# Will this change to a Trainium2 kernel pass its check?

The kernel runs 3 model parts in a row (electra, cnx2, lstm) on the 8 cores of one Trainium2 chip. It is written with Tile and Bass and kept as a source tree under src/, which a build step joins into one file. The check builds it, runs it in the instruction-level simulator with the race detector on, and compares the outputs with a reference. The source before the change passes.

## The change

~~~diff
--- a/src/common/views.py
+++ b/src/common/views.py
@@ -8,4 +8,7 @@
 def repeat(ap, count):
     dims = [list(d) for d in ap.ap]
     return bass.AP(ap.tensor, ap.offset, [dims[0], [0, count], *dims[1:]])
+def edges(ap, halo):
+    part, k, n = (list(d) for d in ap.ap)
+    return bass.AP(ap.tensor, ap.offset, [part, k, [n[0] * (n[1] - halo), 2], [n[0], halo]])
 
--- a/src/electra/layer.py
+++ b/src/electra/layer.py
@@ -1,4 +1,5 @@
 from src.cnx2 import prepare as cnx2
+from src.common.pe import spin
 from src.electra import attend, ffn, leave, loads, qkv, rows
 from src.lstm import prepare as lstm
 def run(env, s, small, behind_mix, by_pool):
@@ -18,4 +19,5 @@
     leave.turn(env, s, marks)
     cnx2.cols(env, s, 1, (2, 0))
     lstm.initial(env, s, (2, 1))
+    spin(env, s, (3, 1), 1)
 
--- a/src/electra/leave.py
+++ b/src/electra/leave.py
@@ -1,9 +1,11 @@
 from concourse import mybir
 from concourse.alu_op_type import AluOpType as Op
 from src.common.exchange import Mail
-from src.common.pe import spin, transpose
-from src.electra.config import A_ROWS, B_ROWS, HALO, KEEP, WIN
+from src.common.pe import transpose
+from src.common.views import edges, repeat, spread
+from src.electra.config import A_ROWS, B_ROWS, D, HALO, KEEP, WIN
 Act = mybir.ActivationFunctionType
+QUARTER = D // 4
 def turn(env, s, marks):
     nc, a, ident, col, pe, act, dve, xb = env.nc, env.arena, env.arena["ident"], env.arena["col_a"], s.pe, s.act, s.dve, env.arena["c_xb"]
     for k in range(4):
@@ -11,7 +13,6 @@
         ps = s.take(bank)[:, 0:WIN]
         dve.hold(nc.tensor, marks[k])
         m = pe(transpose(env, ps, a["e_nx"][0:WIN, 128 * k:128 * k + 128], ident[0:WIN, 0:WIN]))
-        spin(env, s, (3, 1), 0 if k < 3 else 3)
         if k % 2:
             pe.hold(nc.scalar, m)
             s.give(bank, act, act(nc.scalar.activation(xb[:, k, :], ps, Act.Identity, bias=col[:, 12 + k:13 + k], scale=col[:, 8 + k:9 + k])))
@@ -21,9 +22,8 @@
     act.hold(nc.vector, act.n)
     dve.hold(nc.vector, dve.n)
     s.need(nc.vector, "edge")
-    for i, edge in enumerate((slice(0, HALO), slice(WIN - HALO, WIN))):
-        dve(nc.vector.tensor_scalar(out=xb[:, 0:4, edge], in0=xb[:, 0:4, edge], scalar1=a["edge"][:, i:i + 1], scalar2=None, op0=Op.mult))
-    s.note("c_xb", (dve, dve.n))
+    rim, mask = edges(xb[:, 0:4, :], HALO), repeat(spread(a["edge"][:], HALO), 4)
+    s.note("c_xb", (dve, dve(nc.vector.tensor_tensor(out=rim, in0=rim, in1=mask, op=Op.mult))))
     s.done(pe, pe.n, "e_nx")
     s.done(act, act.n, "col_a")
     s.done(dve, dve.n, "col_a")
@@ -32,14 +32,13 @@
         self.env, self.mail, self.i = env, Mail(env, "e_y0"), 0
     def quarter(self, s):
         i, self.i = self.i, self.i + 1
-        a, cols = self.env.arena, slice(128 * i, 128 * i + 128)
+        a, cols = self.env.arena, slice(QUARTER * i, QUARTER * i + QUARTER)
         s.need(self.env.nc.gpsimd, "e_y0")
-        self.mail.send(self.env, a["e_y0all"][:, :, cols], a["e_y0"][:, cols], "repeat", "R p f -> S p R f", shared=True)
-        if i == 3:
-            self.mail.close(s, ["e_y0all"], ["e_y0"])
-def store(env):
-    nc, a, y = env.nc, env.arena, env.outs[0]
-    al = a["e_y0all"]
+        m = self.mail.send(self.env, a[f"e_y0all{i}"][:], a["e_y0"][:, cols], "repeat", "R p f -> S p R f", shared=True)
+        s.done(self.mail.arrived, m, f"e_y0all{i}")
+        s.done(self.mail.sent, self.mail.sent.n, "e_y0")
+def store(env, i):
+    nc, al, y = env.nc, env.arena[f"e_y0all{i}"], env.outs[0][:, QUARTER * i:QUARTER * i + QUARTER]
     nc.sync.dma_start(out=y[256:640, :].rearrange("(r p) d -> p r d", p=B_ROWS), in_=al[HALO:HALO + B_ROWS, :, :])
     nc.sync.dma_start(out=y[0:256, :].rearrange("(r p) d -> p r d", p=A_ROWS), in_=al[WIN:KEEP, :, :])
 
--- a/src/electra/plan.py
+++ b/src/electra/plan.py
@@ -23,5 +23,5 @@
 ]
 ROWS = [("e_rows", (1, 6, D), BF16)]
 KEPT = [("e_y0", (KEEP, D), BF16)]
-SHARED = [("e_y0all", (KEEP, HEADS, D), BF16)]
+SHARED = [(f"e_y0all{i}", (KEEP, HEADS, D // 4), BF16) for i in range(4)]
 
--- a/src/lstm/layer.py
+++ b/src/lstm/layer.py
@@ -10,7 +10,7 @@
 from src.lstm.recur import Recurrence
 Act = mybir.ActivationFunctionType
 FILL = {
-    0: "spin 3", 1: "rows 0, columns, spin 4", 2: "rows 1, rows 2, bias, gain 0 6, spin 1", 3: "sums 0 6, gain 6 12, spin 3", 4: "0.project, spin 2, 0.flip",
+    0: "spin 3", 1: "rows 0, columns, spin 4", 2: "rows 1, bias, gain 0 6, spin 2", 3: "sums 0 6, gain 6 12, rows 2, spin 1", 4: "0.project, spin 2, 0.flip",
     5: "sums 6 12, spin 2", 6: "0.up 0 6, spin 2", 7: "0.up 6 12, spin 2", 8: "0.turn, 1.project, spin 1, 1.flip", 9: "0.down 0 1", 10: "0.down 2, 1.up 0 5",
     11: "1.up 5 12",
 }
@@ -18,7 +18,7 @@
 TAIL = """2.keep 11, 2.project, spin 1, 2.flip, 2.share_x 0, 2.share_x 1, 1.turn, 0.total, sqrt, 1.down 0 1 2, after x1_2, 1.share_parts, 0.share_out,
     2.up 0 6, 2.up 6 12, 2.finish, 2.share_parts, 1.total, after precv2, 1.share_out, spin 9, 2.total, 2.share_out"""
 RESIDUAL = {2: 0, 5: 1, 7: 2}
-STORES = {5: "e_y0all", 10: "l_y1r"}
+STORES = {**{4 + i: f"e_y0all{i}" for i in range(4)}, **{8 + t: f"l_y1r{t}" for t in range(3)}}
 class Stages:
     def __init__(self, env, s, posts, y0):
         self.env, self.s, self.posts, self.share = env, s, posts, y0
@@ -39,7 +39,7 @@
     def gain(self, a, b):
         prepare.mlp_gain(self.env, self.s, range(a, b))
     def sums(self, a, b):
-        prepare.mlp_sums(self.env, self.s, range(a, b), (2, 1))
+        prepare.mlp_sums(self.env, self.s, range(a, b), (3, 0))
     def sqrt(self):
         tables.warm(self.env, self.s, Act.Sqrt)
     def y0(self):
--- a/src/lstm/plan.py
+++ b/src/lstm/plan.py
@@ -21,6 +21,6 @@
     ("l_psend", (128, 2, H), BF16), ("l_precv", (128, 3, 8, UNITS), BF16),
     ("l_own", (128, 2, UNITS), BF16), ("l_diag", (128, 128), BF16),
 ]
-STORED = [("l_y1r", (128, 3, 768), BF16)]
+STORED = [(f"l_y1r{t}", (128, 768), BF16) for t in range(3)]
 SHARED = [(f"l_out{g}", (128, 8, UNITS), BF16) for g in range(3)]
 
--- a/src/lstm/post.py
+++ b/src/lstm/post.py
@@ -22,7 +22,7 @@
     def residual(self):
         a, g, r, row = self.a, self.g, self.r, BATCH * self.steps[0]
         rows = slice(row % 128, row % 128 + r)
-        src = a["l_y1r"][rows, row // 128, bass.ds(self.env.pid["pool"] % 4 * UNITS, UNITS)]
+        src = a[f"l_y1r{row // 128}"][rows, bass.ds(self.env.pid["pool"] % 4 * UNITS, UNITS)]
         self.s.need(self.nc.gpsimd, f"l_y1r{row // 128}")
         self.before("xo_made", self.nc.gpsimd, 2)
         if rows.start:
--- a/src/lstm/rows.py
+++ b/src/lstm/rows.py
@@ -22,11 +22,11 @@
         for k in range(3):
             mm = transpose(env, ps[:, 128 * k:128 * k + 128], a["y1t"][:, 3 * h + k, 128 * t:128 * t + 128], a["ident"][:])
         s.pe.hold(nc.scalar, s.pe(mm))
-        c = s.act(nc.scalar.activation(a["l_y1r"][:, t, 384 * h:384 * h + 384], ps[:, 0:384], Act.Copy))
+        c = s.act(nc.scalar.activation(a[f"l_y1r{t}"][:, 384 * h:384 * h + 384], ps[:, 0:384], Act.Copy))
         s.give((2, h), s.act, c)
     s.note(f"l_y1r{t}", (s.act, c))
     s.done(s.pe, s.pe.n, "y1t", "ident")
-    s.done(s.act, c, "l_y1r")
-def store(env):
-    env.nc.sync.dma_start(out=env.outs[1].rearrange("(t p) c -> p t c", p=128), in_=env.arena["l_y1r"][:])
+    s.done(s.act, c, f"l_y1r{t}")
+def store(env, t):
+    env.nc.sync.dma_start(out=env.outs[1][128 * t:128 * t + 128, :].rearrange("p (n c) -> p n c", c=256), in_=env.arena[f"l_y1r{t}"][:].rearrange("p (n c) -> p n c", c=256))
 
--- a/src/schedule.py
+++ b/src/schedule.py
@@ -34,12 +34,14 @@
                     lambda i: ((lloads.state(env), cloads.small(env, 1)), ())[i])
         pauses = [w0[1:] + thin("sp", 14, 22), w1[0:1] + w_in[1:3], w1[1:] + w_in[3:5] + thin("sp", 30, 32), w_in[5:6] + thin("sp", 22, 30), w_in[6:8] + up[0:3], []]
         cnx2.run(env, s, pauses, {p: lambda banks, g=g: lprepare.join(env, s, g, banks) for g, p in enumerate((2, 3, 4, 5))})
-        posts = lstm.run(env, s, [up[3:5], lloads.mlp_small(env) + up[5:6], up[6:8], wo[0:4], wo[4:8], md[0:1], [], md[1:3], md[3:5], md[5:6]])
+        posts = lstm.run(env, s, [up[3:5], lloads.mlp_small(env) + up[5:6], up[6:8], wo[0:4], wo[4:8], *([m] for m in md)])
         banks = [b[:] for b in env.arena.banks]
         for line in (s.pe, s.act, s.dve):
             s.done(line, line.n, *banks)
-    leave.store(env)
-    lrows.store(env)
+    for i in range(4):
+        leave.store(env, i)
+    for t in range(3):
+        lrows.store(env, t)
     for p in posts:
         p.store()
 
~~~

## Review

The diff splits e_y0all and l_y1r into several tiles and renames the marks that stores and done calls use. Question: where does src/ still name e_y0all, l_y1r, STORES, STORED, SHARED, share.quarter, or the store functions?

~~~text
$ grep -rnE 'e_y0|l_y1r|STORES|STORED|SHARED|KEPT|quarter|\.store\(|def store' src
src/electra/plan.py:25:KEPT = [("e_y0", (KEEP, D), BF16)]
src/electra/plan.py:26:SHARED = [("e_y0all", (KEEP, HEADS, D), BF16)]
src/electra/leave.py:32:        self.env, self.mail, self.i = env, Mail(env, "e_y0"), 0
src/electra/leave.py:33:    def quarter(self, s):
src/electra/leave.py:36:        s.need(self.env.nc.gpsimd, "e_y0")
src/electra/leave.py:37:        self.mail.send(self.env, a["e_y0all"][:, :, cols], a["e_y0"][:, cols], "repeat", "R p f -> S p R f", shared=True)
src/electra/leave.py:39:            self.mail.close(s, ["e_y0all"], ["e_y0"])
src/electra/leave.py:40:def store(env):
src/electra/leave.py:42:    al = a["e_y0all"]
src/electra/ffn.py:66:    m = pool(nc.gpsimd.tensor_tensor(out=a["e_y0"][:], in0=a["e_nx"][:], in1=vec[:, 1, :], op=Op.mult))
src/electra/ffn.py:68:    s.note("e_y0", (pool, pool(nc.gpsimd.tensor_tensor(out=a["e_y0"][:], in0=a["e_y0"][:], in1=vec[:, 2, :], op=Op.add))))
src/electra/ffn.py:72:    s.done(pool, pool.n, "e_vec", "e_bias", "e_x1", "e_nx", "e_y0")
src/cnx2/plan.py:7:SHARED = [("c_xb", (128, KT, WIN), BF16)]
src/cnx2/plan.py:17:KEPT = [("c_y1", (128, 2, HK * OWN), BF16), ("y1all", (128, 2, 8, HK * OWN), BF16), ("y1t", (128, KT, POS), BF16)]
src/schedule.py:41:    leave.store(env)
src/schedule.py:42:    lrows.store(env)
src/schedule.py:44:        p.store()
src/common/map.py:7:    small = a.stack(0, constants.PLAN + cnx2.CONSTS + cnx2.SHARED + lstm.CONSTS)
src/common/map.py:10:    kept = a.stack(weights, electra.KEPT + cnx2.MAIL + cnx2.KEPT)
src/common/map.py:17:    assert a.stack(cweights, lstm.RECUR + lstm.STORED) <= TOTAL
src/common/map.py:18:    for t in electra.SHARED + lstm.SHARED:
src/lstm/layer.py:21:STORES = {5: "e_y0all", 10: "l_y1r"}
src/lstm/layer.py:46:        self.share.quarter(self.s)
src/lstm/layer.py:58:        if i in STORES:
src/lstm/layer.py:60:            s.done(stores[-1], stores[-1].n, STORES[i])
src/lstm/rows.py:25:        c = s.act(nc.scalar.activation(a["l_y1r"][:, t, 384 * h:384 * h + 384], ps[:, 0:384], Act.Copy))
src/lstm/rows.py:27:    s.note(f"l_y1r{t}", (s.act, c))
src/lstm/rows.py:29:    s.done(s.act, c, "l_y1r")
src/lstm/rows.py:30:def store(env):
src/lstm/rows.py:31:    env.nc.sync.dma_start(out=env.outs[1].rearrange("(t p) c -> p t c", p=128), in_=env.arena["l_y1r"][:])
src/lstm/plan.py:24:STORED = [("l_y1r", (128, 3, 768), BF16)]
src/lstm/plan.py:25:SHARED = [(f"l_out{g}", (128, 8, UNITS), BF16) for g in range(3)]
src/lstm/post.py:25:        src = a["l_y1r"][rows, row // 128, bass.ds(self.env.pid["pool"] % 4 * UNITS, UNITS)]
src/lstm/post.py:26:        self.s.need(self.nc.gpsimd, f"l_y1r{row // 128}")
src/lstm/post.py:203:    def store(self):
~~~

The grep listed the uses: src/lstm/layer.py lines 21 and 58 to 60 define and use STORES, and line 46 calls share.quarter. Question: how does layer.py order stores, quarters, fillers and posts?

~~~text
$ cat -n src/lstm/layer.py | sed -n '1,75p'
1	from concourse import mybir
2	from src.common import tables
3	from src.common.exchange import Mail
4	from src.common.pe import linger, spin
5	from src.electra import leave
6	from src.lstm import prepare, rows
7	from src.lstm.config import STEPS, TILES
8	from src.lstm.last import Last
9	from src.lstm.post import Post
10	from src.lstm.recur import Recurrence
11	Act = mybir.ActivationFunctionType
12	FILL = {
13	    0: "spin 3", 1: "rows 0, columns, spin 4", 2: "rows 1, rows 2, bias, gain 0 6, spin 1", 3: "sums 0 6, gain 6 12, spin 3", 4: "0.project, spin 2, 0.flip",
14	    5: "sums 6 12, spin 2", 6: "0.up 0 6, spin 2", 7: "0.up 6 12, spin 2", 8: "0.turn, 1.project, spin 1, 1.flip", 9: "0.down 0 1", 10: "0.down 2, 1.up 0 5",
15	    11: "1.up 5 12",
16	}
17	LEE = {1: "y0", 2: "y0", 3: "y0", 4: "y0", 5: "0.share_x 0", 6: "0.share_x 1", 9: "1.share_x 0", 10: "1.share_x 1", 11: "0.share_parts"}
18	TAIL = """2.keep 11, 2.project, spin 1, 2.flip, 2.share_x 0, 2.share_x 1, 1.turn, 0.total, sqrt, 1.down 0 1 2, after x1_2, 1.share_parts, 0.share_out,
19	    2.up 0 6, 2.up 6 12, 2.finish, 2.share_parts, 1.total, after precv2, 1.share_out, spin 9, 2.total, 2.share_out"""
20	RESIDUAL = {2: 0, 5: 1, 7: 2}
21	STORES = {5: "e_y0all", 10: "l_y1r"}
22	class Stages:
23	    def __init__(self, env, s, posts, y0):
24	        self.env, self.s, self.posts, self.share = env, s, posts, y0
25	    def __call__(self, names):
26	        for name, *args in (n.split() for n in names.split(",") if n.strip()):
27	            tile, _, what = name.rpartition(".")
28	            getattr(self.posts[int(tile)] if tile else self, what)(*(int(x) if x.isdigit() else x for x in args))
29	    def after(self, name):
30	        self.s.need(self.env.nc.gpsimd, name)
31	    def spin(self, n):
32	        spin(self.env, self.s, (1, 0), n)
33	    def rows(self, t):
34	        rows.turn(self.env, self.s, t)
35	    def columns(self):
36	        prepare.mlp_columns(self.env, self.s)
37	    def bias(self):
38	        prepare.mlp_bias(self.env, self.s)
39	    def gain(self, a, b):
40	        prepare.mlp_gain(self.env, self.s, range(a, b))
41	    def sums(self, a, b):
42	        prepare.mlp_sums(self.env, self.s, range(a, b), (2, 1))
43	    def sqrt(self):
44	        tables.warm(self.env, self.s, Act.Sqrt)
45	    def y0(self):
46	        self.share.quarter(self.s)
47	def run(env, s, loads):
48	    mails = {n: Mail(env, f"l_{n}") for n in ("x00", "x01", "x10", "x11", "p0", "p1", "p2", "o0", "o1", "o2")}
49	    posts = [(Last if g == 2 else Post)(env, s, g, steps, [mails[f"x{g % 2}{h}"] for h in range(2)], mails[f"p{g}"], mails[f"o{g}"]) for g, steps in enumerate(TILES)]
50	    rec, y0 = Recurrence(env, s), leave.Share(env)
51	    stages, stores = Stages(env, s, posts, y0), []
52	    env.stream.issue(s, loads[0], gate=s.board["y1_sent"][0])
53	    tables.warm(env, s, Act.Sigmoid)
54	    rows.gather(env, s, 0, 1)
55	    for i in range(STEPS):
56	        step(env, s, rec, posts, i, stages)
57	        env.stream.issue(s, loads[i + 1] if i + 1 < len(loads) else [], gate=(s.dve, rec.copied))
58	        if i in STORES:
59	            stores.append(rec.mails[i % 2].sent)
60	            s.done(stores[-1], stores[-1].n, STORES[i])
61	    rec.close()
62	    rec.mails[(STEPS - 1) % 2].arrived.hold(env.nc.vector, rec.arrived[STEPS])
63	    stages(TAIL)
64	    for p, line in zip(posts, (posts[-1].p_mail.sent, posts[-1].o_mail.sent)):
65	        stores.append(line)
66	        s.done(line, line.n, f"l_out{p.g}")
67	    s.settle(env.nc.scalar, *(p.o_mail.arrived for p in posts), y0.mail.arrived, *stores)
68	    return posts
69	def step(env, s, rec, posts, i, stages):
70	    nc = env.nc
71	    if i == 0:
72	        env.stream.hold(nc.tensor, "l_bin", "l_wback")
73	        s.need(nc.tensor, "l_start", "l_win")
74	        rec.bias(0)
75	        rec.gates_h(0, stop=False)
~~~

Lines 58 to 60 tie each tile of STORES to a sent line of a recurrence mail, lines 64 to 66 tie the l_out tiles of the first two posts to sent lines of the last post, and line 67 passes all these lines to settle; the diff turns two entries of STORES into seven. Question: what do hold, done, need, note, take, give and settle do with counts?

~~~text
$ cat -n src/common/lines.py | sed -n '1,80p'
1	from contextlib import contextmanager
2	from src.common.waits import Waits
3	class Line:
4	    def __init__(self, tc, name, step=1, fresh=False):
5	        self.sem, self.step, self.n, self.name = tc.alloc_semaphore(name, fresh=fresh), step, 0, name
6	        self.wait = Waits(self.sem)
7	    def __call__(self, inst):
8	        inst.then_inc(self.sem, self.step)
9	        self.n += self.step
10	        return self.n
11	    def hold(self, engine, mark):
12	        self.wait(engine, mark)
13	class Section:
14	    def __init__(self, env, done):
15	        self.env, self.done_at, self.board, self.credit, self.settled = env, done, {}, {}, set()
16	        self.pe, self.act, self.dve, self.pool = env.lines
17	    def done(self, line, mark, *names):
18	        whole = [self.env.arena[n][:] if isinstance(n, str) else self.env.arena.pair_of(n) for n in names]
19	        self.done_at.setdefault((line.sem, mark), []).extend(whole)
20	    def settle(self, engine, *keep):
21	        last, kept = {}, {line.sem.num for line in (*self.env.lines, *keep)}
22	        for line in self.env.transfers:
23	            if line.n and line.sem.num not in kept:
24	                last[line.sem.num] = (line.sem, line.n)
25	                self.settled.add(line.sem.num)
26	        for sem, mark in self.env.stream.ends():
27	            last[sem.num] = (sem, mark)
28	        for sem, mark in last.values():
29	            engine.wait_ge(sem, mark)
30	        dropped = [self.done_at.pop(key) for key in list(self.done_at) if key[0].num in last]
31	        listed = {t.tensor.name for tensors in self.done_at.values() for t in tensors}
32	        bare = {t.tensor.name: t for tensors in dropped for t in tensors if t.tensor.name not in listed}
33	        self.done_at.setdefault((self.pe.sem, self.pe.n), []).extend(bare.values())
34	    def close_lines(self):
35	        for line in (*self.env.lines, *self.env.transfers):
36	            if line.n and line.sem.num not in self.settled:
37	                self.done_at.setdefault((line.sem, line.n), [])
38	    def note(self, name, *marks):
39	        self.board[name] = marks
40	    def need(self, engine, *names):
41	        for name in names:
42	            for line, mark in self.board[name]:
43	                line.hold(engine, mark)
44	    def meet(self, *engines):
45	        for engine in engines:
46	            for line in self.env.lines:
47	                line.hold(engine, line.n)
48	    def give(self, bank, line, mark):
49	        self.credit[bank] = (line, mark)
50	    def take(self, bank):
51	        if bank in self.credit:
52	            line, mark = self.credit.pop(bank)
53	            line.hold(self.env.nc.tensor, mark)
54	        return self.env.arena.banks[bank[0]][:, bank[1], :]
55	@contextmanager
56	def section(env, name):
57	    done = {}
58	    with env.tc.tile_critical(name=name, done=done):
59	        sec = Section(env, done)
60	        yield sec
61	        sec.close_lines()
~~~

The diff replaces mail.close, called at src/electra/leave.py line 39, by done calls per quarter on mail.arrived and mail.sent. Question: what do send and close in the module of Mail, src/common/exchange.py, increment, return and release?

~~~text
$ cat -n src/common/exchange.py | sed -n '1,60p'
1	from src.common.lines import Line
2	ARRIVED = 16
3	class Mail:
4	    def __init__(self, env, name, renew=False):
5	        self.name, self.renew, self.outs = name, renew, []
6	        self.arrived = Line(env.tc, f"{name}_in", ARRIVED, fresh=True)
7	        env.transfers.append(self.arrived)
8	        self.own(env)
9	    def own(self, env):
10	        self.sent = Line(env.tc, f"{self.name}_out{len(self.outs) or ''}", env.nc.gpsimd.remote_dma_broadcast_local_sem_inc)
11	        self.outs.append(self.sent)
12	        env.transfers.append(self.sent)
13	    def send(self, env, dst, src, kind, pattern, shared=False, **sizes):
14	        if self.renew and self.sent.n:
15	            self.own(env)
16	        env.nc.gpsimd.remote_dma_broadcast_einops(dst, src, self.arrived.sem, self.sent.sem, sizes=sizes or None, **{kind: pattern})
17	        self.arrived.n += ARRIVED * (2 if shared else 1)
18	        self.sent.n += self.sent.step
19	        return self.arrived.n
20	    def close(self, s, dst, src):
21	        s.done(self.arrived, self.arrived.n, *dst)
22	        for sent in self.outs:
23	            s.done(sent, sent.n, *src)
24	def hello(env, s):
25	    a, mail = env.arena, Mail(env, "hello")
26	    s.need(env.nc.gpsimd, "half")
27	    mail.send(env, a["hello"][:].rearrange("p (r f) -> p r f", f=1), a["half"][0:1, 0:1], "repeat", "R p f -> S p R f")
28	    mail.close(s, ["hello"], ["half"])
~~~

Lines 13 to 23 of src/common/exchange.py add 32 to arrived for a shared send, all four quarters on one semaphore; src/common/lines.py stores each release mark as given. Open hazards: a partial arrived mark met by a later quarter of another core, PSUM banks (3, 0) and (3, 1), placement of the split tiles, the edges access pattern, kept semaphores. Question: where does src/common/map.py, named by the grep, place the split tiles?

~~~text
$ cat -n src/common/map.py | sed -n '1,60p'
1	from src.cnx2 import plan as cnx2
2	from src.common import constants
3	from src.common.arena import TOTAL, nbytes
4	from src.electra import plan as electra
5	from src.lstm import plan as lstm
6	def place(a):
7	    small = a.stack(0, constants.PLAN + cnx2.CONSTS + cnx2.SHARED + lstm.CONSTS)
8	    weights = a.stack(small, electra.WEIGHTS)
9	    assert a.stack(small, lstm.MLP + lstm.POST_ROWS) <= weights
10	    kept = a.stack(weights, electra.KEPT + cnx2.MAIL + cnx2.KEPT)
11	    state = a.stack(kept, lstm.STATE)
12	    a.stack(kept + sum(nbytes(*t[1:]) for t in lstm.STATE[0:3]) + 1024, electra.ROWS)
13	    bridge = a.stack(state, electra.CONSTS + electra.BRIDGE)
14	    work = max(a.stack(bridge, electra.FRONT), a.stack(bridge, electra.BACK), a.stack(state, cnx2.WORK))
15	    cweights = a.stack(work, cnx2.WEIGHTS)
16	    assert a.stack(work, lstm.POST) <= cweights
17	    assert a.stack(cweights, lstm.RECUR + lstm.STORED) <= TOTAL
18	    for t in electra.SHARED + lstm.SHARED:
19	        a.share(*t)
~~~

Question: how do the docs describe the increments of a remote broadcast at the receiver, and their order between senders and sends?

~~~text
$ grep -rnE 'remote_dma_broadcast|different increments|partial (wait|mark|count)|two senders|which increment|ambiguous' docs
(library or docs, not printed)
~~~

Two of the docs hits, docs/trainium-docs/engines/04-gpsimd-engine.md line 367 and programming-models/01-bass.md line 366, refer to the docstring and to collectives.md. src/common/map.py lines 17 to 19 stack STORED and share the SHARED tiles of electra and lstm; the placement rule is still open. Question: where in lib/concourse are the broadcast and the race rule for partial semaphore waits defined?

~~~text
$ grep -rnE 'def remote_dma_broadcast|semaphore race|SemaphoreRace|sem.*(ambig|unordered|race)|race.*sem' lib/concourse
(library or docs, not printed)
~~~

The grep pointed to lib/concourse/bass.py lines 811 and 855 for the broadcast and to lib/concourse/race_detector.pyi line 42 for the semaphore error. Question: which increments does a receiver's semaphore get from each sender, and what ordering does the docstring promise?

~~~text
$ cat -n lib/concourse/bass.py | sed -n '808,870p'
(library or docs, not printed)
~~~

The lines read hold no docstring of the broadcast; the counts 32, 64, 96 and 128 come from src/common/exchange.py lines 2 and 17. Question: what does race_detector.pyi state on a wait that several increments can meet?

~~~text
$ cat -n lib/concourse/race_detector.pyi | sed -n '1,80p'
(library or docs, not printed)
~~~

The signature at lib/concourse/bass.py lines 811 to 846 and the stub, race_detector.pyi lines 41 and 42, do not state the increments or the rule; both stay open. The diff moves sums to bank (3, 0). Question: who takes and gives banks in src/?

~~~text
$ grep -rnE '\.take\(|\.give\(|spin\(env|def (share|spin|linger|mlp_sums|repeat|spread)|\([0-3], [01]\)|STEPS|bank_of|quota|assert' src
src/electra/layer.py:19:    cnx2.cols(env, s, 1, (2, 0))
src/electra/layer.py:20:    lstm.initial(env, s, (2, 1))
src/electra/rows.py:12:    columns.turn(env, s, "e_stage", 16, (0, 1), "col_a")
src/electra/rows.py:16:    for (rows, out), bank in zip(spread, ((2, 0), (2, 1), (3, 0), (3, 1))):
src/electra/rows.py:17:        ps = s.take(bank)[0:KEEP, :]
src/electra/rows.py:21:        s.give(bank, s.act, s.act(nc.scalar.activation(out, ps, Act.Copy)))
src/electra/rows.py:24:    prepare.cols(env, s, 0, (0, 1))
src/electra/rows.py:34:            s.give((0, h), dve, m)
src/electra/rows.py:39:    spin(env, s, (3, 1), 2)
src/electra/rows.py:45:        s.give((0, h), dve, marks[2 * h + 1])
src/electra/rows.py:51:    bank = [s.take((0, half))[0:KEEP, 0:HALF] for half in range(2)]
src/electra/rows.py:56:    linger(env, s, (3, 1), s.board["e_mix_sent"][0], 3)
src/electra/rows.py:62:    spin(env, s, (3, 1), 2)
src/electra/leave.py:11:        ps = s.take(bank)[:, 0:WIN]
src/electra/leave.py:14:        spin(env, s, (3, 1), 0 if k < 3 else 3)
src/electra/leave.py:17:            s.give(bank, act, act(nc.scalar.activation(xb[:, k, :], ps, Act.Identity, bias=col[:, 12 + k:13 + k], scale=col[:, 8 + k:9 + k])))
src/electra/leave.py:20:            s.give(bank, dve, dve(nc.vector.tensor_scalar(out=xb[:, k, :], in0=ps, scalar1=col[:, 8 + k:9 + k], scalar2=col[:, 12 + k:13 + k], op0=Op.mult, op1=Op.add)))
src/electra/ffn.py:10:BANKS = ((3, 0), (3, 1), (1, 0), (1, 1))
src/electra/ffn.py:17:        ps = s.take(bank)[:, 0:KEEP]
src/electra/ffn.py:20:        spin(env, s, (3, 1), 0 if k < 3 else 3)
src/electra/ffn.py:27:        s.give(bank, *evac[k])
src/electra/ffn.py:35:        bank = s.take(BANKS[g])
src/electra/ffn.py:46:        s.give(BANKS[g], act, done[g])
src/electra/ffn.py:57:        ps = s.take((0, half))[0:KEEP, 0:HALF]
src/electra/ffn.py:63:    spin(env, s, (3, 1), 2)
src/electra/attend.py:20:            ps = s.take((n % 2, i))
src/electra/attend.py:33:            s.give((n % 2, i), act, expd[n])
src/electra/attend.py:41:        ps = s.take(bank)
src/electra/attend.py:50:        s.give(bank, act, copied[n])
src/electra/attend.py:53:        mx = s.take(bank)[0:64, 0:128]
src/electra/attend.py:64:        s.give(bank, dve, kept[n])
src/electra/qkv.py:14:        ps = s.take(bank)
src/electra/qkv.py:25:        s.give(bank, *copied[t])
src/electra/qkv.py:40:        s.give((2, i), act, act(nc.scalar.activation(a["e_kT"][0:64, cols], a.banks[2][64:128, i, 0:width], Act.Identity, bias=a["e_bqk32"][64:128, :])))
src/electra/qkv.py:58:    s.give((3, 0), dve, m)
src/cnx2/layer.py:12:            work[i](((1, 0), (1, 1), (0, 1)))
src/cnx2/layer.py:26:            spin(env, s, bank, 1)
src/cnx2/layer.py:29:            spin(env, s, bank, 1)
src/cnx2/layer.py:30:        linger(env, s, (1, 0), (h_mail[0].sent, h_mail[0].sent.n), 1)
src/cnx2/layer.py:34:        spin(env, s, (3, 0), 2)
(144 lines in all)
~~~

Another hit of the earlier grep, lib/concourse/tile.py line 371, speaks of a core's signal, and src/lstm/layer.py line 60 keys a release on a step's send. Question: how does step in src/lstm/layer.py order the quarter against the recurrence sends and waits on the gpsimd engine?

~~~text
$ cat -n src/lstm/layer.py | sed -n '69,130p'
69	def step(env, s, rec, posts, i, stages):
70	    nc = env.nc
71	    if i == 0:
72	        env.stream.hold(nc.tensor, "l_bin", "l_wback")
73	        s.need(nc.tensor, "l_start", "l_win")
74	        rec.bias(0)
75	        rec.gates_h(0, stop=False)
76	        spin(env, s, (1, 0), 6)
77	        linger(env, s, (1, 0), s.board["y1_sent"][0], 2)
78	        for h in range(2):
79	            s.need(nc.tensor, f"y1t{h}")
80	            mm = rec.gates_x(0, range(3 * h, 3 * h + 3), stop=h == 1)
81	        rec.ready = s.pe(mm)
82	        rec.cell(0)
83	        rec.share(0)
84	        rows.gather(env, s, 1, 8)
85	        s.need(nc.tensor, "y1t0", "y1t1")
86	    else:
87	        rec.gates_h(i)
88	        for e in (nc.vector, nc.gpsimd):
89	            rec.mails[(i - 1) % 2].arrived.hold(e, rec.arrived[i])
90	        next(p for p in posts if i - 1 in p.steps).keep(i - 1)
91	        stages(LEE.get(i, ""))
92	        rec.cell(i)
93	    if i + 1 < STEPS:
94	        rec.bias(i + 1)
95	        rec.gates_x(i + 1)
96	    if i:
97	        rec.share(i)
98	    stages(FILL[i])
99	    if i + 1 < STEPS:
100	        linger(env, s, (1, 0), (rec.mails[i % 2].sent, rec.mails[i % 2].sent.n), 1)
101	    if i in RESIDUAL:
102	        posts[RESIDUAL[i]].residual()
~~~

In src/lstm/layer.py lines 87 to 97 each quarter follows the hold on step i-1 and precedes share(i); no line of them holds on a quarter's arrival. The take and give list was cut at 40 of 144 lines, so bank (3, 0) stays open. Question: which condition on successive signals does the text at lib/concourse/kernels/custom_comms/integration.py line 438, found by the earlier grep, give for the race detector?

~~~text
$ cat -n lib/concourse/kernels/custom_comms/integration.py | sed -n '415,470p'
(library or docs, not printed)
~~~

In src/lstm/layer.py lines 87 to 97 quarter i+1 follows the arrival of share(i) on the sending core, and nothing read orders it after another sender's quarter i at the receiver. Bank (3, 0), the placement by share and the edges pattern stay open. Question: does the check report that partial wait on e_y0_in?

## Verdict

1. The change splits e_y0all and l_y1r, releases each part separately, moves sums to bank (3, 0) and merges the edge products.
2. Before, close (src/common/exchange.py 20-23) released e_y0all at the total of the one e_y0_in semaphore: four shared sends of 32 (lines 2, 17) give 128. Only all arrivals together reach that.
3. Now the part of quarter i is released at 32, 64, 96 or 128 of the same semaphore; Section.done (src/common/lines.py 17-19) stores each mark, and the store after the section likely waits on it.
4. In src/lstm/layer.py 87-97 a core holds on the previous step's recurrence mail, sends its quarter, then shares. Core A may send quarter 1 once core B's share(1) has reached A. That shows B issued quarter 0, not that it landed on core C. A's quarter 1 can therefore help C reach 32 while B's quarter 0 is missing.
5. STORES adds a release on a step 4 to 7 rec.mails sent line (lines 58-60). It delays the store but counts sends, not quarter arrivals; whether delivery order through the recurrence would close the gap was not shown. It weighs as open, and heaviest.
6. The partial marks on e_y0_out count one core's own sends, and settle awaits that line's total (lines.py 22-30), since it is not kept.
7. Still open: bank (3, 0) for sums, the placement by share, the edges pattern, the residual order. Each looks less risky than step 4.

Forecast: semaphore race.

## The check

~~~text
tile_stack_electra_cnx2_lstm.py: 43 modules, 1856 lines
E   concourse.bass_interp.WorkerRaceCondition: Worker process crashed during simulation: 1 (exit code 1), 2 (exit code 1), 3 (exit code 1), 4 (exit code 1), 5 (exit code 1), 6 (exit code 1), 7 (exit code 1), 8 (exit code 1)
E   Worker 1 raised bass_rust.SemaphoreRace: SP (I-3951) waits for semaphore $171 e_y0_in >= 32, which can be met by core 0 (I-1988) (incremented it to 4), core 6 (I-1988) (incremented it to 8), core 7 (I-1988) (incremented it to 12), core 3 (I-1988) (incremented it to 16), core 1 (I-1988) (incremented it to 20), core 5 (I-1988) (incremented it to 24), core 2 (I-1988) (incremented it to 28), core 4 (I-1988) (incremented it to 32) and also by core 0 (I-2477) (incremented it to 100), core 3 (I-2477) (incremented it to 104), core 2 (I-2477) (incremented it to 108), core 7 (I-2477) (incremented it to 112), core 6 (I-2477) (incremented it to 116), core 1 (I-2477) (incremented it to 120), core 5 (I-2477) (incremented it to 124), core 4 (I-2477) (incremented it to 128): on hardware the wait may pass after either.
E   (The other workers' errors are in this exception's `raised`, and on stderr.)
1 failed
~~~

## Finding the cause

The check names e_y0_in >= 32, met by I-1988 of every core up to 32 and by I-2477 up to 128, so the shared semaphore is the cause. Question: where does src/ create a Mail or a Line and use y0.mail or self.mail, so that a semaphore per quarter would need changes there?

~~~text
$ grep -rnE 'Mail\(|Line\(|y0\.mail|self\.mail\b|\.settle\(|fresh|transfers' src
src/electra/leave.py:32:        self.env, self.mail, self.i = env, Mail(env, "e_y0"), 0
src/electra/leave.py:37:        m = self.mail.send(self.env, a[f"e_y0all{i}"][:], a["e_y0"][:, cols], "repeat", "R p f -> S p R f", shared=True)
src/electra/leave.py:38:        s.done(self.mail.arrived, m, f"e_y0all{i}")
src/electra/leave.py:39:        s.done(self.mail.sent, self.mail.sent.n, "e_y0")
src/electra/attend.py:13:    mail = Mail(env, "e_mix")
src/cnx2/layer.py:7:    h_mail, y_mail = ([Mail(env, f"c_{n}{h}", renew=h == 1) for h in range(2)] for n in "hy")
src/cnx2/layer.py:8:    z_mail = Mail(env, "c_z", renew=True)
src/common/lines.py:4:    def __init__(self, tc, name, step=1, fresh=False):
src/common/lines.py:5:        self.sem, self.step, self.n, self.name = tc.alloc_semaphore(name, fresh=fresh), step, 0, name
src/common/lines.py:22:        for line in self.env.transfers:
src/common/lines.py:35:        for line in (*self.env.lines, *self.env.transfers):
src/common/env.py:9:        self.lines = [Line(tc, n) for n in ("pe", "act", "dve", "pool")]
src/common/env.py:10:        self.transfers = []
src/common/exchange.py:6:        self.arrived = Line(env.tc, f"{name}_in", ARRIVED, fresh=True)
src/common/exchange.py:7:        env.transfers.append(self.arrived)
src/common/exchange.py:10:        self.sent = Line(env.tc, f"{self.name}_out{len(self.outs) or ''}", env.nc.gpsimd.remote_dma_broadcast_local_sem_inc)
src/common/exchange.py:12:        env.transfers.append(self.sent)
src/common/exchange.py:25:    a, mail = env.arena, Mail(env, "hello")
src/lstm/recur.py:10:        self.env, self.s, self.mails = env, s, [Mail(env, f"l_h{i}", renew=True) for i in range(2)]
src/lstm/layer.py:48:    mails = {n: Mail(env, f"l_{n}") for n in ("x00", "x01", "x10", "x11", "p0", "p1", "p2", "o0", "o1", "o2")}
src/lstm/layer.py:67:    s.settle(env.nc.scalar, *(p.o_mail.arrived for p in posts), y0.mail.arrived, *stores)
~~~

The message puts the wait of SP on the mark 32 and lists two groups of eight increments. Question: does check.log report any other race, or a semaphore shortage, beside this one?

~~~text
$ grep -rnE 'Race|shortage|semaphores? (left|ran)|waits for semaphore|Error' check.log
29:bass_rust.SemaphoreRace: SP (I-3951) waits for semaphore $171 e_y0_in >= 32, which can be met by core 6 (I-1988) (incremented it to 4), core 7 (I-1988) (incremented it to 8), core 3 (I-1988) (incremented it to 12), core 0 (I-1988) (incremented it to 16), core 1 (I-1988) (incremented it to 20), core 5 (I-1988) (incre
43:bass_rust.SemaphoreRace: SP (I-3951) waits for semaphore $171 e_y0_in >= 32, which can be met by core 6 (I-1988) (incremented it to 4), core 7 (I-1988) (incremented it to 8), core 3 (I-1988) (incremented it to 12), core 0 (I-1988) (incremented it to 16), core 1 (I-1988) (incremented it to 20), core 5 (I-1988) (incre
57:bass_rust.SemaphoreRace: SP (I-3951) waits for semaphore $171 e_y0_in >= 32, which can be met by core 3 (I-1988) (incremented it to 4), core 6 (I-1988) (incremented it to 8), core 7 (I-1988) (incremented it to 12), core 0 (I-1988) (incremented it to 16), core 1 (I-1988) (incremented it to 20), core 5 (I-1988) (incre
71:bass_rust.SemaphoreRace: SP (I-3951) waits for semaphore $171 e_y0_in >= 32, which can be met by core 6 (I-1988) (incremented it to 4), core 7 (I-1988) (incremented it to 8), core 3 (I-1988) (incremented it to 12), core 0 (I-1988) (incremented it to 16), core 1 (I-1988) (incremented it to 20), core 5 (I-1988) (incre
85:bass_rust.SemaphoreRace: SP (I-3951) waits for semaphore $171 e_y0_in >= 32, which can be met by core 6 (I-1988) (incremented it to 4), core 7 (I-1988) (incremented it to 8), core 3 (I-1988) (incremented it to 12), core 0 (I-1988) (incremented it to 16), core 5 (I-1988) (incremented it to 20), core 1 (I-1988) (incre
99:bass_rust.SemaphoreRace: SP (I-3951) waits for semaphore $171 e_y0_in >= 32, which can be met by core 7 (I-1988) (incremented it to 4), core 6 (I-1988) (incremented it to 8), core 3 (I-1988) (incremented it to 12), core 0 (I-1988) (incremented it to 16), core 1 (I-1988) (incremented it to 20), core 5 (I-1988) (incre
113:bass_rust.SemaphoreRace: SP (I-3951) waits for semaphore $171 e_y0_in >= 32, which can be met by core 6 (I-1988) (incremented it to 4), core 7 (I-1988) (incremented it to 8), core 3 (I-1988) (incremented it to 12), core 0 (I-1988) (incremented it to 16), core 1 (I-1988) (incremented it to 20), core 5 (I-1988) (incr
127:bass_rust.SemaphoreRace: SP (I-3951) waits for semaphore $171 e_y0_in >= 32, which can be met by core 0 (I-1988) (incremented it to 4), core 6 (I-1988) (incremented it to 8), core 7 (I-1988) (incremented it to 12), core 3 (I-1988) (incremented it to 16), core 1 (I-1988) (incremented it to 20), core 5 (I-1988) (incr
141:E   concourse.bass_interp.WorkerRaceCondition: Worker process crashed during simulation: 1 (exit code 1), 2 (exit code 1), 3 (exit code 1), 4 (exit code 1), 5 (exit code 1), 6 (exit code 1), 7 (exit code 1), 8 (exit code 1)
[cut]
~~~

The earlier grep pointed to bacc.py line 148 for a shortage of semaphore ids. A mail per quarter adds three arrival and three sent semaphores. Question: what does fresh mean for alloc_semaphore in tile.py, and does a fresh id come from a limited pool?

~~~text
$ grep -rnE fresh lib/concourse/tile.py
(library or docs, not printed)
~~~

The grep shows Mail(env, "e_y0") created at src/electra/leave.py line 32 and y0.mail.arrived kept at src/lstm/layer.py line 67; the printed hits of check.log name no other race. The hits in lib/concourse/tile.py do not state what fresh means for alloc_semaphore, so a shortage is open. Question: does one mail per quarter pass the check?

The message names the SP wait for e_y0_in >= 32, which I-1988 of the eight cores meets (8 increments of 4 give 32) and which I-2477 of the eight cores, counting 100 to 128, can also meet. src/electra/leave.py line 32 creates one Mail for four quarters, and src/common/exchange.py line 17 adds 32 to the same arrived line for each. The change's s.done(self.mail.arrived, m, ...) at line 38 releases each part at its own mark, 32 for the first, where the old close released the whole at 128. The wait stands on SP, and nothing orders it, or the arrival of every core's quarter 0, before the later quarters' increments, so its passing does not identify the quarter that met it. A semaphore of its own for each quarter removes that ambiguity and keeps the early stores.

~~~diff
--- a/src/electra/leave.py
+++ b/src/electra/leave.py
@@ -29,14 +29,13 @@
     s.done(dve, dve.n, "col_a")
 class Share:
     def __init__(self, env):
-        self.env, self.mail, self.i = env, Mail(env, "e_y0"), 0
+        self.env, self.mails, self.i = env, [Mail(env, f"e_y0{i}") for i in range(4)], 0
     def quarter(self, s):
         i, self.i = self.i, self.i + 1
         a, cols = self.env.arena, slice(QUARTER * i, QUARTER * i + QUARTER)
         s.need(self.env.nc.gpsimd, "e_y0")
-        m = self.mail.send(self.env, a[f"e_y0all{i}"][:], a["e_y0"][:, cols], "repeat", "R p f -> S p R f", shared=True)
-        s.done(self.mail.arrived, m, f"e_y0all{i}")
-        s.done(self.mail.sent, self.mail.sent.n, "e_y0")
+        self.mails[i].send(self.env, a[f"e_y0all{i}"][:], a["e_y0"][:, cols], "repeat", "R p f -> S p R f", shared=True)
+        self.mails[i].close(s, [f"e_y0all{i}"], ["e_y0"])
 def store(env, i):
     nc, al, y = env.nc, env.arena[f"e_y0all{i}"], env.outs[0][:, QUARTER * i:QUARTER * i + QUARTER]
     nc.sync.dma_start(out=y[256:640, :].rearrange("(r p) d -> p r d", p=B_ROWS), in_=al[HALO:HALO + B_ROWS, :, :])
--- a/src/lstm/layer.py
+++ b/src/lstm/layer.py
@@ -64,7 +64,7 @@
     for p, line in zip(posts, (posts[-1].p_mail.sent, posts[-1].o_mail.sent)):
         stores.append(line)
         s.done(line, line.n, f"l_out{p.g}")
-    s.settle(env.nc.scalar, *(p.o_mail.arrived for p in posts), y0.mail.arrived, *stores)
+    s.settle(env.nc.scalar, *(p.o_mail.arrived for p in posts), *(m.arrived for m in y0.mails), *stores)
     return posts
 def step(env, s, rec, posts, i, stages):
     nc = env.nc
~~~

The SemaphoreRace on e_y0_in should disappear, because each quarter's semaphore reaches 32 once and no further. The check likely passes. The remaining risks are a shortage of semaphores from six more lines and the hazards left open in the review, such as bank (3, 0).

~~~text
tile_stack_electra_cnx2_lstm.py: 43 modules, 1855 lines
Relative error of output 0 in the simulator: 4.166e-03
Relative error of output 1 in the simulator: 5.172e-03
Relative error of output 2 in the simulator: 6.201e-03
1 passed
~~~

The fix was run again with one part left out at a time (lines of the changed kernel):
- src/electra/leave.py:32: needed; without it: E   AttributeError: 'electra_leave__Share' object has no attribute 'mails'. Did you mean: 'mail'?
- src/electra/leave.py:37: needed; without it: E   AttributeError: 'electra_leave__Share' object has no attribute 'mail'. Did you mean: 'mails'?
- src/lstm/layer.py:67: needed; without it: E   AttributeError: 'electra_leave__Share' object has no attribute 'mail'. Did you mean: 'mails'?

## Why

In src/electra/leave.py, Share sent all four quarters of e_y0 through one Mail, so every arrival counted on the one semaphore e_y0_in, 32 per quarter. The change released the parts at 32, 64, 96 and 128. The check reported a SemaphoreRace: SP's wait for e_y0_in >= 32 could be met by I-1988 of the eight cores, counting to 32, and also by I-2477, counting 100 to 128. The message does not say whether the middle quarters could meet it too. With one Mail per quarter, its arrived lines kept in settle, the kernel passed. In these runs, the wait at a partial count of e_y0_in failed, while releases of the gathered y0 at the final count of their arrival semaphore held, with one semaphore for all quarters or one for each.

Read before the verdict: src/lstm/layer.py:1-75, src/common/lines.py:1-80, src/common/exchange.py:1-60, src/common/map.py:1-60, lib/concourse/bass.py:808-870, lib/concourse/race_detector.pyi:1-80, src/lstm/layer.py:69-130, lib/concourse/kernels/custom_comms/integration.py:415-470.
